# Will this change to a Trainium2 kernel pass its check?

The kernel runs 3 model parts in a row (mamba780, stable3, mt5d) on the 8 cores of one Trainium2 chip. It is written with Tile and Bass and kept as a source tree under src/, which a build step joins into one file. The check builds it, runs it in the instruction-level simulator with the race detector on, and compares the outputs with a reference. The source before the change passes.

## The change

~~~diff
--- a/src/common/core.py
+++ b/src/common/core.py
@@ -1,4 +1,4 @@
-from dataclasses import dataclass, field
+from dataclasses import dataclass
 from typing import Any
 @dataclass
 class Core:
@@ -9,7 +9,6 @@
     pid: Any = None
     consts: Any = None
     stream: Any = None
-    live: dict = field(default_factory=dict)
     @property
     def nc(self):
         return self.tc.nc
--- a/src/common/norms.py
+++ b/src/common/norms.py
@@ -1,4 +1,4 @@
-from src.common.types import ACT, ALU, F32, P
+from src.common.types import ACT, ALU
 def inv_root(core, out, total, count, eps):
     nc = core.nc
     nc.scalar.activation(out, total, ACT.Ln, scale=1.0 / count, bias=core.consts.eps(eps, out.shape[0]))
--- a/src/common/types.py
+++ b/src/common/types.py
@@ -4,7 +4,6 @@
 ALU = mybir.AluOpType
 ACT = mybir.ActivationFunctionType
 AX = mybir.AxisListType
-ENG = mybir.EngineType
 BYTES = {BF: 2, F32: 4}
 P = 128
 CORES = 8
--- a/src/common/warm.py
+++ b/src/common/warm.py
@@ -1,4 +1,4 @@
-from src.common.types import BF, F32, P
+from src.common.types import F32, P
 COLS = 512
 class Warmer:
     def __init__(self, core, bank, name):
--- a/src/schedule.py
+++ b/src/schedule.py
@@ -46,10 +46,11 @@
     bias_rows = bias.rows()
     cached = stable_plan.Values(core)
     xn = norm.normalized(core, s, y0)
-    kt.pump(3, "a", banks=(0, 1, 6, 7))
+    kt.pump(4, "a", banks=(0, 1, 6, 7))
     h = norm.transposed(core, s, xn)
+    kt.pump(1, "a")
     rows, v = qkv.project(core, s, h, bias_rows)
-    kt.pump(5, "a", section=False)
+    kt.pump(3, "a", section=False)
     Warmer(core, 7, "turned").run(2)
     turned, prod, own = qkv.turned(core, s, rows)
     kt.pump(5, "va", section=False)
--- a/src/stable3/layer.py
+++ /dev/null
@@ -1,18 +0,0 @@
-from src.stable3 import keys, norm, oproj, plan, qkv, scores, softmax, tables, values
-def run(core, w, kt):
-    y0 = core.live["y0"]
-    tab = tables.Tables(core, w)
-    x = oproj.doubled(core, w, y0)
-    h = norm.transposed(core, w, norm.normalized(core, w, y0))
-    turned = qkv.queries(core, w, tab, h)
-    spread = scores.spread_queries(core, w, tab, turned)
-    k = qkv.turn_rows(core, w, qkv.project(core, w, h, "k", 5))
-    v = qkv.project(core, w, h, "v", 6)
-    own = qkv.own_scores(core, w, turned, k)
-    cached = plan.Values(core)
-    out = plan.Output(core)
-    s = scores.cache_scores(core, w, kt, spread)
-    p, new = softmax.weights(core, w, s, own)
-    mixed = values.mix(core, w, tab, cached, p, new, v)
-    core.live["x2"] = oproj.run(core, w, out, mixed, x)
-
--- a/src/stable3/values.py
+++ b/src/stable3/values.py
@@ -3,7 +3,6 @@
 from src.stable3 import config as c
 from src.stable3.softmax import GROUP
 PAIRS_A_CHUNK = 8
-CHUNKS = c.PAIRS // PAIRS_A_CHUNK
 FOLDS = 3
 class Mix:
     def __init__(self, core, w, tables, p):
~~~

## Review

The diff moves the kt.pump calls in src/schedule.py around lines 46 to 56 and removes several names and src/stable3/layer.py. This read of the hunk and its surroundings asks which modules kt, norm, qkv and stable_plan are, and what work stands before and after the moved pumps.

~~~text
$ cat -n src/schedule.py | sed -n '1,80p'
1	from src.common.consts import Consts
2	from src.common.warm import Warmer
3	from src.handover import Handover
4	from src.mamba780 import layer as mamba
5	from src.mamba780 import outproj as mamba_out
6	from src.mamba780 import plan as mamba_plan
7	from src.mt5d import layer as mt5
8	from src.mt5d import memory as mt5_memory
9	from src.mt5d import norm as mt5_norm
10	from src.mt5d import plan as mt5_plan
11	from src.mt5d import selfattn as mt5_self
12	from src.mt5d.blocks import PAIRS, SLOTS, Heads
13	from src.stable3 import fold, norm, oproj, qkv, scores, softmax, tables, values
14	from src.stable3 import keys as stable_keys
15	from src.stable3 import plan as stable_plan
16	CHUNK = 5
17	def run(core):
18	    nc, stream = core.nc, core.stream
19	    nc.scalar.preload_act_table_set(Consts.LN_EXP)
20	    core.consts = Consts(core)
21	    m = mamba_plan.Weights(core)
22	    m_out = mamba_out.Output(core, m)
23	    s = stable_plan.Weights(core)
24	    for i in range(3):
25	        s.load(i)
26	    kt = stable_keys.Transposer(core)
27	    for i in range(6):
28	        kt.load(i)
29	    s.load_small(core)
30	    t_gains = mt5_plan.Gains(core)
31	    m_out.send(*mamba.front(core, m))
32	    warm = Warmer(core, 0, "fold")
33	    tab = tables.Tables(core, s)
34	    s.small_vectors(core)
35	    t_gains = t_gains.columns(core)
36	    bias = fold.Bias(core, s)
37	    bias.add(0, warm)
38	    fold.weights(core, s, 0, warm)
39	    y0 = m_out.finish()
40	    bias.add(1, warm)
41	    fold.weights(core, s, 1)
42	    bias.add(2, warm)
43	    fold.weights(core, s, 2)
44	    kt.pump(CHUNK, "v")
45	    bias.diagonals(m.acts)
46	    bias_rows = bias.rows()
47	    cached = stable_plan.Values(core)
48	    xn = norm.normalized(core, s, y0)
49	    kt.pump(3, "a", banks=(0, 1, 6, 7))
50	    h = norm.transposed(core, s, xn)
51	    rows, v = qkv.project(core, s, h, bias_rows)
52	    kt.pump(5, "a", section=False)
53	    Warmer(core, 7, "turned").run(2)
54	    turned, prod, own = qkv.turned(core, s, rows)
55	    kt.pump(5, "va", section=False)
56	    spread = scores.spread_queries(core, s, tab, turned, kt, Warmer(core, 7, "spread"))
57	    out = stable_plan.Output(core)
58	    own = qkv.own_scores(core, prod, own)
59	    sc, sm = scores.CacheScores(core, s, kt, spread), softmax.Softmax(core, s)
60	    mix = values.Mix(core, s, tab, sm.p)
61	    sc.chunk(CHUNK)
62	    sc.chunk(CHUNK - 1)
63	    cached.load_last()
64	    out.load("near")
65	    sm.row_parts(0, sc.out)
66	    sc.chunk()
67	    sm.row_maximum(0, own, 2)
68	    sc.chunk()
69	    sm.exponents(0, sc.out, 3)
70	    sm.row_parts(1, sc.out)
71	    sc.chunk()
72	    sm.row_maximum(1, own, 2)
73	    sc.chunk()
74	    sm.exponents(1, sc.out, 3)
75	    sm.row_parts(2, sc.out)
76	    mix.group_total(0)
77	    mix.chunk(0, cached)
78	    sm.row_maximum(2, own, 2)
79	    mix.chunk(1, cached)
80	    handover = Handover(core, s)
~~~

Lines 13 to 56 of src/schedule.py show that kt is stable_keys.Transposer, that banks 0, 1, 6 and 7 are passed only on the line 49 pump, and that the total before line 56 stays 18 pumped items (5+3+5+5 against 5+4+1+3+5 of the change, which is also 18). This read of src/stable3/keys.py asks what pump does by default with banks, section and engine letters.

~~~text
$ cat -n src/stable3/keys.py | sed -n '1,70p'
1	from src.common.pipeline import Pipeline
2	from src.common.transpose import transpose
3	from src.common.types import BF, P
4	from src.stable3 import config as c
5	from src.stable3 import plan
6	PER_BANK = 8
7	CHUNK_BLOCKS = plan.CHUNK // 2 * c.BLOCKS
8	UNITS = c.PAIRS * c.BLOCKS // PER_BANK
9	PER_CHUNK = CHUNK_BLOCKS // PER_BANK
10	class Transposer:
11	    def __init__(self, core):
12	        self.core, self.keys = core, plan.Keys(core)
13	        self.done, self.chunks = 0, []
14	        self.load = self.keys.load
15	        self.pipeline = Pipeline(core, (0, 1, 6, 7), "keys")
16	    def block(self, pair, k):
17	        i = pair * c.BLOCKS + k
18	        assert i < self.done * PER_BANK, "this block has not been transposed"
19	        return self.chunks[i // CHUNK_BLOCKS][:, i % CHUNK_BLOCKS, :]
20	    def pump(self, units, engines="vavav", banks=(0, 1), section=True):
21	        left = min(units, UNITS - self.done)
22	        while left > 0:
23	            count = min(left, (-self.done) % PER_CHUNK or PER_CHUNK) if section else 1
24	            todo = range(self.done, self.done + count)
25	            if count == 1:
26	                self._step(self.done, engines, banks[self.done % len(banks)])
27	            else:
28	                self._section(todo, engines, banks[:count])
29	            self.done, left = self.done + count, left - count
30	    def _bank(self, b):
31	        return self.core.arena.bank(b, [P, PER_BANK, P], BF, name=f"s_kt{self.done}bank{b}")
32	    def _engine(self, unit, engines):
33	        nc = self.core.nc
34	        return nc.scalar if engines[unit % len(engines)] == "a" else nc.vector
35	    def _step(self, unit, engines, bank):
36	        ps = self._bank(bank)
37	        self._fill(unit)(ps)
38	        self._empty(unit)(self._engine(unit, engines), ps)
39	    def _section(self, units, engines, banks):
40	        psum = {b: self._bank(b) for b in banks}
41	        steps = [
42	            (banks[n % len(banks)], self._fill(i), self._engine(i, engines), self._empty(i)) for n, i in enumerate(units)
43	        ]
44	        tiles = [self.chunks[-1], self.keys.raw[len(self.chunks) - 1], self.core.consts.ident]
45	        self.pipeline.run(steps, psum, tiles)
46	    def _fill(self, unit):
47	        chunk, at = divmod(unit * PER_BANK, CHUNK_BLOCKS)
48	        if at == 0:
49	            self.chunks.append(self.keys.transposed_chunk(chunk))
50	        flat = self.keys.raw[chunk][:].rearrange("p b f -> p (b f)")
51	        def fill(ps):
52	            for j in range(PER_BANK):
53	                last = transpose(self.core, ps[:, j, :], flat[:, (at + j) * P : (at + j + 1) * P])
54	            return last
55	        return fill
56	    def _empty(self, unit):
57	        chunk, at = divmod(unit * PER_BANK, CHUNK_BLOCKS)
58	        dst = self.chunks[chunk][:, at : at + PER_BANK, :]
59	        scalar = self.core.nc.scalar
60	        return lambda engine, ps: (engine.copy if engine is scalar else engine.tensor_copy)(dst, ps[:])
~~~

Lines 20 to 29 of keys.py show that a pump of one unit, or one with section false, goes through _step, in banks 0 and 1 by default; the line 49 pump uses banks[:count]. Hazards to settle: chunk tiles placed earlier, bank sharing with transposed and project, and scheduling order. This read of src/stable3/plan.py, imported on line 5, asks for CHUNK and where raw and transposed chunks lie.

~~~text
$ cat -n src/stable3/plan.py | sed -n '1,80p'
1	from src.common import stream, vectors
2	from src.common.types import BF, F32, P
3	from src.common.vectors import rows_of
4	from src.stable3 import config as c
5	CHUNK = 16
6	class Weights:
7	    def __init__(self, core):
8	        self.core, self.width = core, 3 * c.COLS
9	        region = core.arena.region("wqkv")
10	        self.small = core.arena.region("l2")
11	        self.late = core.arena.region("l2b")
12	        self.tiles, self.at = [], {}
13	        for i, (first, count) in enumerate(c.TILES):
14	            blocks = list(range(first, first + count))
15	            blocks += [k + c.KX for k in blocks if k + c.KX < c.KD]
16	            self.at.update({k: (i, n) for n, k in enumerate(blocks)})
17	            size = len(blocks) * self.width
18	            t = region.tile([P, size + 8], BF, name=f"s_wqkv{i}")
19	            core.nc.vector.memset(t[:, size:], 0.0)
20	            self.tiles.append(t)
21	    def load(self, i):
22	        t, (first, count) = self.tiles[i], c.TILES[i]
23	        parts = []
24	        for j, n in enumerate("qkv"):
25	            src = self.core.ins["stable3_w_" + n]
26	            for at, start in ((0, first),) + (((count, first + c.KX),) if first + c.KX < c.KD else ()):
27	                rows = stream.rows_by_block(src[start * P : (start + count) * P, :], P)
28	                dst = t[:, at * self.width : (at + count) * self.width].rearrange("p (k c) -> p k c", k=count)
29	                parts.append((dst[:, :, j * c.COLS : (j + 1) * c.COLS], rows))
30	        self.core.stream.load(t, *parts)
31	    def blocks_of(self, tile):
32	        return [k for k, (i, _) in self.at.items() if i == tile]
33	    def columns(self, k, first, last):
34	        tile, n = self.at[k]
35	        return self.tiles[tile][:, n * self.width + first : n * self.width + last]
36	    def load_small(self, core):
37	        ins, small = core.ins, core.consts.keep
38	        self.rows = small.tile([2 * c.KD, P], BF, name="s_rows")
39	        for i, n in enumerate(("g_a", "b_a")):
40	            stream.small(core, self.rows[i * c.KD : (i + 1) * c.KD, :], rows_of(ins["stable3_" + n]), "gpsimd")
41	        self.angle_row = small.tile([1, 2 * c.HALF], BF, name="s_anglerow")
42	        for i, n in enumerate(("cos", "sin")):
43	            stream.small(core, self.angle_row[:, i * c.HALF : (i + 1) * c.HALF], ins["stable3_" + n][:, :], "gpsimd")
44	    def small_vectors(self, core):
45	        nc, t = core.nc, self.small.tile
46	        ps = vectors.columns(core, self.rows, 6, "s_rowps")
47	        self.gains, self.gains32 = t([P, 2, c.KD], BF, name="s_gains"), t([P, 2, c.KD], F32, name="s_gains32")
48	        for tile in (self.gains, self.gains32):
49	            nc.vector.tensor_copy(tile[:].rearrange("p i k -> p (i k)"), ps[:])
50	        ps = vectors.on_all_partitions(core, self.angle_row, c.B, 6, "s_angleps")
51	        self.angles = t([c.B, 2, c.HALF], F32, name="s_angles")
52	        nc.vector.tensor_copy(self.angles[:].rearrange("b i e -> b (i e)"), ps[:])
53	def cache_view(cache, first, count):
54	    return cache[first : first + count].rearrange("b h (p s) e -> (h p) b (s e)", s=c.SLO)
55	SLOT = CHUNK * c.SLO * c.E * 2
56	class Keys:
57	    def __init__(self, core):
58	        self.core, self.at = core, core.arena.region("kt").at
59	        self.raw = []
60	        for i in range(c.B // CHUNK):
61	            t = core.arena.place(self.at + (i + 1) * SLOT, [P, CHUNK, c.SLO * c.E], BF, f"s_kin{i}")
62	            self.raw.append(t)
63	    def load(self, i):
64	        t = self.raw[i]
65	        self.core.stream.load(t, (t[:], cache_view(self.core.ins["stable3_k_past"], i * CHUNK, CHUNK)))
66	    def transposed_chunk(self, i):
67	        return self.core.arena.place(self.at + i * SLOT, [P, CHUNK // 2 * c.BLOCKS, P], BF, f"s_kt{i}")
68	class Values:
69	    def __init__(self, core):
70	        self.core, self.chunks = core, []
71	        region = core.arena.region("vc")
72	        for _ in range(c.B // CHUNK - 1):
73	            self._load(region)
74	    def load_last(self):
75	        self._load(self.core.arena.region("vlast"))
76	    def _load(self, region):
77	        i = len(self.chunks)
78	        t = region.tile([P, CHUNK, c.SLO * c.E], BF, name=f"s_v{i}")
79	        self.core.stream.load(t, (t[:], cache_view(self.core.ins["stable3_v_past"], i * CHUNK, CHUNK)))
80	        self.chunks.append(t)
~~~

Lines 61 and 67 of plan.py show that transposed chunk i is placed at slot i, and raw chunk i at slot i+1, so each transposed chunk after chunk 0 lies over the raw chunk before it. The pump's cut points therefore decide which sections start a chunk. This grep of src/stable3/config.py, imported by keys.py line 4, asks for BLOCKS, PAIRS, B, KD and KX.

~~~text
$ grep -rnE = src/stable3/config.py
2:B = 96
3:FIRST = P - B
4:D = 2560
5:TWICE = 1024
6:HEADS = 32 // CORES
7:E = 80
8:COLS = HEADS * E
9:KD = 20
10:KX = 12
11:TILES = ((0, 4), (4, 4), (8, 4))
12:HALF = 10
13:SLO = 4
14:SHI = 32
15:PAIRS = B // 2
16:BLOCKS = 5
17:COMBOS = 8
18:SCALE = 0.111803399
19:EPS = 1e-6
20:NEAR = 96
21:FAR = 224
22:X2 = CORES * NEAR
23:PAD = 128
26:PARTS = [(k, combo) for k in range(BLOCKS) for combo in combos(k)]
27:FIRST_PART = [sum(len(combos(j)) for j in range(k)) for k in range(BLOCKS + 1)]
~~~

The pump lines of keys.py left open who else uses banks 0, 1, 6 and 7 around the moved calls. This read of src/stable3/norm.py, called at src/schedule.py lines 48 and 50, asks which banks normalized and transposed take and on which engines they read them.

~~~text
$ cat -n src/stable3/norm.py | sed -n '1,60p'
1	from src.common import norms
2	from src.common.transpose import transpose_blocks
3	from src.common.types import ALU, BF, F32, P
4	from src.stable3 import config as c
5	PIECE = 512
6	def normalized(core, w, y0):
7	    nc, t = core.nc, w.small.tile
8	    flat = y0[:, : c.D - c.TWICE]
9	    pieces = c.D // PIECE
10	    stats = t([P, pieces, 6], F32, name="s_stats")
11	    own = flat.shape[1] // PIECE
12	    for i in range(own):
13	        nc.vector.bn_stats(stats[:, i, :], flat[:, i * PIECE : (i + 1) * PIECE])
14	    nc.vector.tensor_copy(stats[:, own:, :], stats[:, : pieces - own, :])
15	    moments = t([P, 2], F32, name="s_moments")
16	    nc.vector.bn_aggr(moments[:], stats[:].rearrange("p a b -> p (a b)"))
17	    r = t([P, 1], F32, name="s_r")
18	    norms.inv_root(core, r[:], moments[:, 1:2], 1, c.EPS)
19	    out = t([P, flat.shape[1]], BF, name="s_xn")
20	    nc.vector.tensor_scalar(out[:], flat, moments[:, 0:1], r[:], op0=ALU.subtract, op1=ALU.mult)
21	    return out
22	def transposed(core, w, xn):
23	    nc = core.nc
24	    h = w.small.tile([P, c.KX, c.B], BF, name="s_h")
25	    for first, blocks, bank in ((0, 8, 2), (8, 4, 3)):
26	        ps = core.arena.bank(bank, [P, blocks, P], BF, name=f"s_xt{bank}")
27	        transpose_blocks(core, ps, xn, range(first, first + blocks))
28	        nc.vector.tensor_copy(h[:, first : first + blocks, :], ps[:, :, c.FIRST :])
29	    return h
~~~

The diff puts a one-unit pump between norm.transposed and qkv.project. This read of src/stable3/qkv.py, called at src/schedule.py line 51, asks which banks and engines project and turned use.

~~~text
$ cat -n src/stable3/qkv.py | sed -n '1,70p'
1	from src.common.matmul import chain
2	from src.common.transpose import transpose
3	from src.common.types import ALU, AX, BF, F32, P
4	from src.stable3 import config as c
5	HALF_COLS = 3 * c.COLS // 2
6	def project(core, w, h, bias):
7	    nc, t = core.nc, w.small.tile
8	    ps = core.arena.bank(4, [c.B, 2, 512], name="s_qkvps")
9	    out = t([c.B, 3 * c.COLS], F32, name="s_qkv")
10	    for i in range(2):
11	        cols = slice(i * HALF_COLS, (i + 1) * HALF_COLS)
12	        chain(nc, ps[:, i, :HALF_COLS], [(h[:, k, :], w.columns(k, cols.start, cols.stop)) for k in range(c.KX)])
13	        nc.vector.tensor_tensor(out[:, cols], ps[:, i, :HALF_COLS], bias[:, cols], op=ALU.add)
14	    v = t([c.B, c.COLS + P - c.E], BF, name="s_v")
15	    nc.gpsimd.memset(v[:, c.COLS :], 0.0)
16	    nc.gpsimd.tensor_copy(v[:, : c.COLS], out[:, 2 * c.COLS :])
17	    return out, v
18	def turned(core, w, rows):
19	    nc, t, half = core.nc, w.small.tile, c.HALF
20	    qk = rows[:, : 2 * c.COLS].rearrange("b (n e) -> b n e", e=c.E)
21	    heads = 2 * c.HEADS
22	    parts = []
23	    for i, n in enumerate(("cos", "sin")):
24	        part = t([c.B, heads, 2, half], F32, name="s_" + n)
25	        angle = w.angles[:, i, :].unsqueeze(1).unsqueeze(1).to_broadcast([c.B, heads, 2, half])
26	        nc.vector.tensor_tensor(part[:], qk[:, :, : 2 * half].rearrange("b n (a e) -> b n a e", a=2), angle, op=ALU.mult)
27	        parts.append(part)
28	    cos, sin = parts
29	    nc.vector.tensor_tensor(qk[:, :, :half], cos[:, :, 0, :], sin[:, :, 1, :], op=ALU.subtract)
30	    nc.vector.tensor_tensor(qk[:, :, half : 2 * half], cos[:, :, 1, :], sin[:, :, 0, :], op=ALU.add)
31	    q = t([c.B, c.COLS], BF, name="s_q")
32	    nc.vector.tensor_copy(q[:], rows[:, : c.COLS])
33	    ps = core.arena.bank(6, [c.E, c.HEADS, c.B], BF, name="s_qtps")
34	    for n in range(c.HEADS):
35	        transpose(core, ps[:, n, :], q[:, n * c.E : (n + 1) * c.E])
36	    columns = t([c.E, c.B, c.HEADS], BF, name="s_qt")
37	    nc.vector.tensor_copy(columns[:].rearrange("e b n -> e n b"), ps[:])
38	    prod = t([c.B, c.HEADS, c.E], F32, name="s_qk")
39	    flat = prod[:].rearrange("b n e -> b (n e)")
40	    nc.gpsimd.tensor_tensor(flat, q[:], rows[:, c.COLS : 2 * c.COLS], op=ALU.mult)
41	    own = t([c.B, c.HEADS], F32, name="s_own")
42	    return columns, prod, own
43	def own_scores(core, prod, own):
44	    core.nc.vector.tensor_reduce(own[:], prod[:], axis=AX.X, op=ALU.add)
45	    return own
~~~

config.py gives BLOCKS 5, PAIRS 48, so PER_CHUNK is 5 and UNITS 30; norm.transposed uses banks 2 and 3, project a tile that starts at bank 4, turned bank 6. Hazards: H1 the section with four units takes bank 7 too; H2 section semaphore counts change; H3 unit 9 in bank 1 before project; H4 chunk 2 over raw 1. This read of src/common/pipeline.py, imported by keys.py line 1, asks how counts and waits are formed.

~~~text
$ cat -n src/common/pipeline.py | sed -n '1,70p'
1	class Pipeline:
2	    def __init__(self, core, banks, name):
3	        self.core, self.banks = core, banks
4	        self.full = core.tc.alloc_semaphore(name + "_full")
5	        self.empty = {b: core.tc.alloc_semaphore(f"{name}_empty{b}") for b in banks}
6	    def run(self, steps, psum, others):
7	        nc, counts, plan = self.core.nc, {}, []
8	        for i, (bank, fill, engine, evacuate) in enumerate(steps):
9	            counts[bank] = counts.get(bank, 0) + 1
10	            plan.append((i, bank, counts[bank], fill, engine, evacuate))
11	        tiles = [*others, *(psum[b] for b in counts)]
12	        done = {(self.empty[b], n): tiles for b, n in counts.items()}
13	        done[self.full, len(plan)] = tiles
14	        with self.core.tc.tile_critical(done=done):
15	            for i, bank, turn, fill, engine, evacuate in plan:
16	                if turn > 1:
17	                    nc.tensor.wait_ge(self.empty[bank], turn - 1)
18	                fill(psum[bank]).then_inc(self.full, 1)
19	                engine.wait_ge(self.full, i + 1)
20	                evacuate(engine, psum[bank]).then_inc(self.empty[bank], 1)
~~~

Lines 12 to 20 of pipeline.py answer the question: each run waits on absolute counts from 1, so a later run needs the counts taken afresh, and H1 needs every owner of bank 7. This grep over src/, from the banks in schedule.py lines 49 and 53, asks who takes a bank and who opens a section.

~~~text
$ grep -rnE 'bank\(|Warmer\(|Pipeline\(|tile_critical|\.pump\(|on_all_partitions\(|vectors\.columns\(' src
src/stable3/norm.py:26:        ps = core.arena.bank(bank, [P, blocks, P], BF, name=f"s_xt{bank}")
src/stable3/values.py:14:        self.total = core.arena.bank(5, [P, c.HEADS, c.B], name="s_lps")
src/stable3/values.py:32:        self.sums = core.arena.bank(0, [P, c.PAIRS, 2, c.HEADS], name="s_ops")
src/stable3/values.py:39:        ps = core.arena.bank((4, 7, 2)[i % 3], [P, PAIRS_A_CHUNK, parts, c.HEADS], name=f"s_pvps{i}")
src/stable3/tables.py:23:        ps = core.arena.bank(7, [P, c.BLOCKS, c.E], BF, name="s_foldps")
src/stable3/plan.py:46:        ps = vectors.columns(core, self.rows, 6, "s_rowps")
src/stable3/plan.py:50:        ps = vectors.on_all_partitions(core, self.angle_row, c.B, 6, "s_angleps")
src/stable3/fold.py:10:        self.ps = core.arena.bank(3, [P, BLOCKS], name="s_biasps")
src/stable3/fold.py:32:        ps = core.arena.bank(4, [c.B, 2, 512], name="s_biasrowps")
src/stable3/scores.py:12:            kt.pump(1)
src/stable3/scores.py:13:        ps = core.arena.bank(2 + k % 3, [P, c.PAIRS, 2, c.HEADS], name=f"s_qsps{k}")
src/stable3/scores.py:32:            self.ps = self.core.arena.bank(5 + bank, [P, PAIRS_A_BANK, c.COMBOS, c.HEADS], name=f"s_sps{bank}")
src/stable3/scores.py:35:            self.kt.pump((i + 1) * units // len(pairs) - i * units // len(pairs))
src/stable3/softmax.py:21:        ps = self.core.arena.bank(bank, [c.B, c.HEADS, c.SHI], name=f"s_maxps{g}")
src/stable3/softmax.py:29:        ps = core.arena.bank(bank, [P, GROUP], BF, name=f"s_maxrow{g}")
src/stable3/qkv.py:8:    ps = core.arena.bank(4, [c.B, 2, 512], name="s_qkvps")
src/stable3/qkv.py:33:    ps = core.arena.bank(6, [c.E, c.HEADS, c.B], BF, name="s_qtps")
src/stable3/oproj.py:11:    ps = core.arena.bank(5, [P, c.NEAR], name="s_nearps")
src/stable3/oproj.py:24:            self.ps = self.core.arena.bank(0, [P, c.FAR], name="s_farps")
src/stable3/keys.py:15:        self.pipeline = Pipeline(core, (0, 1, 6, 7), "keys")
src/stable3/keys.py:30:    def _bank(self, b):
src/stable3/keys.py:31:        return self.core.arena.bank(b, [P, PER_BANK, P], BF, name=f"s_kt{self.done}bank{b}")
src/stable3/keys.py:36:        ps = self._bank(bank)
src/stable3/keys.py:40:        psum = {b: self._bank(b) for b in banks}
src/mamba780/mix.py:7:    ps = core.arena.bank(6, [P, c.T], name="m_linkps")
src/mamba780/mix.py:14:    ps = core.arena.bank(2, [P, c.VB, P], BF, name="m_valps")
src/mamba780/mix.py:31:    ps = core.arena.bank(3, [P, c.VB, c.T], name="m_mixps")
src/mamba780/mix.py:50:    total = core.arena.bank(2, [P, 1], name="m_sqps")
src/mamba780/inproj.py:10:        ps = a.bank(bank, [P, count, c.T], BF, name=f"m_xt{bank}")
src/mamba780/inproj.py:23:    ps = a.bank(6, [P, c.T], F32, name="m_rps")
src/mamba780/inproj.py:31:        self.ps = core.arena.bank(bank, [P, blocks, c.T], F32, name=name)
src/mamba780/layer.py:9:    warm = Warmer(core, 0, "front")
src/mamba780/decay.py:8:    ps = core.arena.bank(6, [P, c.HEADS], F32, name="m_dtps")
src/mamba780/decay.py:23:    ps = a.bank(6, [P, c.HEADS], F32, name="m_runps")
src/mamba780/decay.py:29:        ps = a.bank(bank, [P, len(heads), c.T], F32, name=f"m_runb{bank}")
src/mamba780/vectors.py:10:        self.ps = vectors.columns(core, w.rows, 6, "m_rowps")
src/mamba780/vectors.py:20:        ps = vectors.on_all_partitions(core, w.head_row, P, 6, "m_headps")
src/mamba780/vectors.py:23:        ps = core.arena.bank(7, [P, c.HEADS, c.KD], BF, name="m_wdtps")
src/mamba780/conv.py:20:    ps = core.arena.bank(bank, [P, len(blocks), c.T], name=f"m_conv{bank}")
src/mamba780/outproj.py:20:            ps = core.arena.bank(4 + b, [P, PER_BANK], name=f"m_yps{b}")
(75 lines in all)
~~~

The grep showed bank 7 taken by s_foldps in tables.py line 23 and m_wdtps in mamba780/vectors.py line 23, among 75 lines of which 40 were printed, so the list is not complete. H2 is open: the changed section hands five done counts in place of four to tile_critical (pipeline.py lines 12 to 14). This grep of lib/concourse asks where done and its clears are implemented.

~~~text
$ grep -rnE 'def tile_critical|critical.*done|done.*critical|def alloc_semaphore|done_sem|done: *dict|done=' lib/concourse
(library or docs, not printed)
~~~

The grep pointed to lib/concourse/tile_rust.pyi lines 734 to 854 for alloc_semaphore and tile_critical. The reset of the counts (H2) is undecided. This read of the lines around 849 asks what done entries promise, how semaphores begin each section, and whether a limit applies.

~~~text
$ cat -n lib/concourse/tile_rust.pyi | sed -n '846,925p'
(library or docs, not printed)
~~~

Lines 849 to 855 of tile_rust.pyi gave only the signature: done maps a semaphore and count to tiles, with no word on resets or limits. H2 stays open on that. This grep of docs, from the names tile_critical and alloc_semaphore in pipeline.py, asks how a section clears its semaphores and signals its end.

~~~text
$ grep -rnE 'tile_critical|done=|alloc_semaphore' docs
(library or docs, not printed)
~~~

Line 147 of docs/trainium-docs/programming-models/02-tile.md answers H2's reset: done values count from each section's entry, and a tile under several keys waits for all. H5 is open: names the diff deletes, and BF in the Warmer of src/common/warm.py, whose bank 7 tile follows the section. This grep of src asks who uses those names and how that bank is taken.

~~~text
$ grep -rnE '\bENG\b|\blive\b|\bCHUNKS\b|stable3\.layer|stable3 import .*layer|def bank|def place|default_factory|(^|[^._A-Za-z])COLS\b|bank\(bank, |BF.*name=name|^def inv_root|^class Warmer' src
src/stable3/norm.py:26:        ps = core.arena.bank(bank, [P, blocks, P], BF, name=f"s_xt{bank}")
src/stable3/config.py:8:COLS = HEADS * E
src/stable3/layer.py:3:    y0 = core.live["y0"]
src/stable3/layer.py:17:    core.live["x2"] = oproj.run(core, w, out, mixed, x)
src/stable3/values.py:6:CHUNKS = c.PAIRS // PAIRS_A_CHUNK
src/stable3/softmax.py:21:        ps = self.core.arena.bank(bank, [c.B, c.HEADS, c.SHI], name=f"s_maxps{g}")
src/stable3/softmax.py:29:        ps = core.arena.bank(bank, [P, GROUP], BF, name=f"s_maxrow{g}")
src/mamba780/config.py:15:COLS = D // CORES
src/mamba780/inproj.py:10:        ps = a.bank(bank, [P, count, c.T], BF, name=f"m_xt{bank}")
src/mamba780/inproj.py:31:        self.ps = core.arena.bank(bank, [P, blocks, c.T], F32, name=name)
src/mamba780/decay.py:29:        ps = a.bank(bank, [P, len(heads), c.T], F32, name=f"m_runb{bank}")
src/mamba780/conv.py:20:    ps = core.arena.bank(bank, [P, len(blocks), c.T], name=f"m_conv{bank}")
src/common/warm.py:2:COLS = 512
src/common/warm.py:3:class Warmer:
src/common/warm.py:6:        self.out = core.arena.bank(bank, [P, COLS], F32, name="warm_" + name)
src/common/warm.py:7:    def run(self, times, cols=COLS):
src/common/warm.py:11:    def behind(self, tile, times, cols=COLS):
src/common/arena.py:39:    def place(self, offset, shape, dtype, name):
src/common/arena.py:46:    def bank(self, first, shape, dtype=F32, name=None):
src/common/core.py:12:    live: dict = field(default_factory=dict)
src/common/vectors.py:7:    ps = core.arena.bank(bank, [P, n + n % 2], BF, name=name)
src/common/vectors.py:11:    ps = core.arena.bank(bank, [partitions, row.shape[1]], name=name)
src/common/types.py:7:ENG = mybir.EngineType
src/common/softmax.py:9:    p = tile([rows, pieces * n], BF, name=name + "p")
src/common/norms.py:2:def inv_root(core, out, total, count, eps):
src/mt5d/norm.py:29:    squares = t([P, c.KD, c.MINE], BF, name=name + "sq")
src/mt5d/norm.py:31:    ps = core.arena.bank(bank, [P, c.MINE], name=name + "ps")
src/mt5d/norm.py:38:    h = t([P, c.KD, c.MINE], BF, name=name)
src/mt5d/config.py:17:COLS = D // CORES
src/mt5d/mlp.py:8:        ps = parts[n] = core.arena.bank(bank, [P, c.HB, c.T], name="t_ps" + n)
src/mt5d/attention.py:7:    ps = core.arena.bank(bank, [P, blocks.count, c.MINE], name=name)
src/mt5d/attention.py:22:        pt = t([size, parts, rows], BF, name=name + "pt")
src/mt5d/attention.py:41:        out = t([P, blocks.count, c.MINE], BF, name=name + "out")
src/mt5d/attention.py:46:    ps = core.arena.bank(bank, [P, c.KD, c.MINE], name=name + "ps")
src/mt5d/blocks.py:34:        self.tile = w.acts.tile([P, c.GROUPS, steps * blocks.pitch], BF, name=name)
src/mt5d/blocks.py:37:    def place(self, src):
src/build.py:181:    def place(name):
~~~

The grep answered most of H5: ENG, CHUNKS, live and default_factory stand only on lines the change deletes, and Warmer takes bank 7 by core.arena.bank at warm.py line 6. It did not show whether warm.py and norms.py use the dropped imports elsewhere, nor how arena.bank orders successive owners. Does the changed kernel pass with those two points weighed as open?

## Verdict

1. The change moves pump cuts: before 5, 3, 5, 5 units; now 5, 4, 1, 3, 5. Both reach 18 before spread_queries, and units 13 to 17 keep their engine and bank.
2. Chunks (H4): PER_CHUNK is 5, so the section holds units 5 to 8 of chunk 1, with one chunk, one raw tile and ident listed. Unit 9 runs as a step. Chunk 2 still begins at unit 10, after project, over raw 1 (plan.py lines 61 and 67). Its copy must follow the raw 1 reads of units 5 to 8, whose fills count towards full (pipeline.py lines 13 and 18), and unit 9's transposes, likely ordered by Tile.
3. Counts (H2): banks 0, 1, 6 and 7 are each filled once, so no empty wait arises inside the section. Empty counts are 1 each, full is 4, and 02-tile.md line 147 counts from entry, so no earlier increment meets them.
4. Banks (H1, H3): the section newly takes bank 7, a semaphore of which exists (keys.py line 15). Warmer follows through arena.bank. Unit 9 takes bank 1; norm uses 2 and 3, project's tile starts at 4. The ordering inside arena.bank was not read and stays open, likely safe.
5. Deleted names (H5): the grep shows no remaining ENG, CHUNKS or live; the BF, F32 and P imports stay open, likely unused.
6. The weightiest risk, bank 7's reuse, likely comes out ordered by done: passes.

Forecast: passes.

## The check

~~~text
tile_stack_mamba780_stable3_mt5d.py: 46 modules, 1741 lines
Relative error of output 0 in the simulator: 4.538e-03
Relative error of output 1 in the simulator: 5.566e-03
Relative error of output 2 in the simulator: 8.391e-03
1 passed
~~~

## What the pass rests on

The check passed, so the two open points did not make it fail; the output does not show why. In the four-unit section, pipeline.py line 19 orders each copy after its fill. With this wait taken away for bank 7, which of the section's units only the added one uses, does the check report a race on that bank?

The change adds unit 8 to the section on bank 7. The order among the instructions of one section body is left to the kernel (02-tile.md, Critical sections), so src/common/pipeline.py line 19, the wait of the copying engine for full to reach i + 1, is what holds the scalar copy of unit 8 behind its eight transposes on the tensor engine. Without it for bank 7, that copy still stands behind unit 7's copy on the scalar queue, and unit 7's count of full does not cover unit 8's fill. The read of bank 7 and the transposes into it should then be unordered, a data race.

~~~diff
--- a/src/common/pipeline.py
+++ b/src/common/pipeline.py
@@ -16,6 +16,7 @@
                 if turn > 1:
                     nc.tensor.wait_ge(self.empty[bank], turn - 1)
                 fill(psum[bank]).then_inc(self.full, 1)
-                engine.wait_ge(self.full, i + 1)
+                if bank != 7:
+                    engine.wait_ge(self.full, i + 1)
                 evacuate(engine, psum[bank]).then_inc(self.empty[bank], 1)
 
~~~

Data race: the race detector likely names RaceCondition between a tensor engine transpose into s_kt5bank7 and the scalar engine copy of unit 8 that reads it.

~~~text
tile_stack_mamba780_stable3_mt5d.py: 46 modules, 1742 lines
E   concourse.bass_interp.WorkerRaceCondition: Worker process crashed during simulation: 2 (exit code 1), 4 (exit code 1), 5 (exit code 1), 6 (exit code 1), 8 (exit code 1)
E   Worker 2 raised bass_rust.PsumBankConflict: PSUM bank conflict (core 1): Activation READ(s_kt5bank7_1088) and the earlier PE WRITE(s_kt5bank7_1088) both use PSUM bank 7, partitions 0-31, and nothing orders them: the earlier instruction is PE instruction #907 and engine Activation is only synchronized with PE instructions through #899. Two engines may not access one 2048-byte PSUM bank within the same 32-partition quadrant at the same time, reads included and whether or not their bytes overlap (here partitions 0-127 on PE and 0-127 on Activation): the bank is one single-ported RAM per partition and the hardware does not arbitrate. On trn2 the NEFF runs to completion and NRT reports TRAINIUM_NC_ERROR_TYPE_PSUM_COLLISION (NRT_EXEC_COMPLETED_WITH_ERR, code 1004), a colliding read can return corrupted data and a colliding Activation or DVE write is mostly dropped; measured for every pairing of a PE write, an Activation read or write and a DVE read or write in one block, clean across quadrants and across banks. Order the two with a semaphore wait, or put them on different banks. (neuro
E   Prior Instruction I-1129 :  PE Matmult out=[dt.bfloat16@s_kt5bank7_1088_set+896:[[1024, 128], [1, 128]]] in=[dt.bfloat16@ident_103_set:[[128, 128], [1, 128]], dt.bfloat16@s_kin1_247_set+3968:[[5120, 128], [1, 128]]] start_tensor_calc=True stop_tensor_calc=True is_transpose=True tile_size=(128, 128) tile_position=(0, 0)  update:S[keys_full]++1 layer=timed_kernel
E   Current Instruction I-1130 : ACT TensorCopy out=[dt.bfloat16@s_kt1_1089_set+3072:[[5120, 128], [1, 1024]]] in=[dt.bfloat16@s_kt5bank7_1088_set:[[1024, 128], [1, 1024]]]  update:S[keys_empty7]++1 layer=timed_kernel
E   Prior WRITE AP: PhysicalAccessPattern(ap=[[1024, 128], [1, 128]], offset=896, dtype=dt.bfloat16, dynamic_ap_info=None, memref='s_kt5bank7_1088', memsetref='s_kt5bank7_1088_set', shape_register=None, bass_ap=None)
E   Current READ AP: PhysicalAccessPattern(ap=[[1024, 128], [1, 1024]], offset=0, dtype=dt.bfloat16, dynamic_ap_info=None, memref='s_kt5bank7_1088', memsetref='s_kt5bank7_1088_set', shape_register=None, bass_ap=None)
E   Prior Instruction Traceback:
E     File "test_sim_stack_mamba780_stable3_mt5d.py", line 1161, in test_tile_stack_mamba780_stable3_mt5d
E       _rtest()
E     File "test_sim_stack_mamba780_stable3_mt5d.py", line 867, in test_tile_stack_mamba780_stable3_mt5d
E       _ret = tile_stack_mamba780_stable3_mt5d_kernel(tc, ins, outs)
E     File "src/main.py:36, in tile_stack_mamba780_stable3_mt5d_kernel
E       schedule__run(core)
E     File "src/schedule.py:49, in schedule__run
E       kt.pump(4, "a", banks=(0, 1, 6, 7))
E     File "src/stable3/keys.py:28, in pump
E       self._section(todo, engines, banks[:count])
E     File "src/stable3/keys.py:45, in _section
E       self.pipeline.run(steps, psum, tiles)
E     File "src/common/pipeline.py:18, in run
E       fill(psum[bank]).then_inc(self.full, 1)
E     File "src/stable3/keys.py:53, in fill
E       last = common_transpose__transpose(self.core, ps[:, j, :], flat[:, (at + j) * common_types__P : (at + j + 1) * common_types__P])
E     File "src/common/transpose.py:4, in common_transpose__transpose
E       return core.nc.tensor.transpose(out, in_, ident[:n, :n])
E   Current Instruction Traceback:
E     File "test_sim_stack_mamba780_stable3_mt5d.py", line 1161, in test_tile_stack_mamba780_stable3_mt5d
E       _rtest()
E     File "test_sim_stack_mamba780_stable3_mt5d.py", line 867, in test_tile_stack_mamba780_stable3_mt5d
E       _ret = tile_stack_mamba780_stable3_mt5d_kernel(tc, ins, outs)
E     File "src/main.py:36, in tile_stack_mamba780_stable3_mt5d_kernel
E       schedule__run(core)
E     File "src/schedule.py:49, in schedule__run
E       kt.pump(4, "a", banks=(0, 1, 6, 7))
E     File "src/stable3/keys.py:28, in pump
E       self._section(todo, engines, banks[:count])
E     File "src/stable3/keys.py:45, in _section
E       self.pipeline.run(steps, psum, tiles)
E     File "src/common/pipeline.py:21, in run
E       evacuate(engine, psum[bank]).then_inc(self.empty[bank], 1)
E     File "src/stable3/keys.py:60, in <lambda>
E       return lambda engine, ps: (engine.copy if engine is scalar else engine.tensor_copy)(dst, ps[:])
E   (The other workers' errors are in this exception's `raised`, and on stderr.)
1 failed
~~~

## Why

The change passes with units 5 to 8 in one section on banks 0, 1, 6 and 7, each filled once. In src/common/pipeline.py the copying engine waits for keys_full to reach i + 1 before it empties a bank. With that wait removed for bank 7, the check failed at src/schedule.py line 49: the Activation read of s_kt5bank7 was unordered with PE instruction #907, a transpose into that tile, Activation being synchronized with PE only through #899. The runs do not isolate what orders bank 7's earlier and later owners, or chunk 2 over raw chunk 1.

The forecast gave RaceCondition as the likely name; Worker 2 raised PsumBankConflict, whose message concerns two engines in one bank.

In this pipeline each copy out of a bank waits for the count to which its own fill brings keys_full; removing that wait for bank 7 failed, and keeping it held.

Read before the verdict: src/schedule.py:1-80, src/stable3/keys.py:1-70, src/stable3/plan.py:1-80, src/stable3/norm.py:1-60, src/stable3/qkv.py:1-70, src/common/pipeline.py:1-70, lib/concourse/tile_rust.pyi:846-925.
